# Will this change to a Trainium2 kernel pass its check?

The kernel runs 3 model parts in a row (loftr, citri, dsdec) on the 8 cores of one Trainium2 chip. It is written with Tile and Bass and kept as a source tree under src/, which a build step joins into one file. The check builds it, runs it in the instruction-level simulator with the race detector on, and compares the outputs with a reference. The source before the change passes.

## The change

~~~diff
--- a/src/citri/conv.py
+++ b/src/citri/conv.py
@@ -3,6 +3,7 @@
 from src.common.gemm import product
 BANKS = (0, 1, 7)
 def diagonals(k, n, blocks):
+    k.nc.gpsimd.wait_ge(k.act, n.act)
     for b in blocks:
         taps = k.a.vc2[:, 0:88].rearrange("p (j b) -> p j b", b=8)[:, :, b]
         k.nc.gpsimd.affine_select(out=k.a.diag[:, b], in_=spread(taps, 2, 128), compare_op=OP.is_equal, fill=0.0, base=0,
--- a/src/citri/load.py
+++ b/src/citri/load.py
@@ -8,15 +8,14 @@
 def excite(k):
     return k.a.wex[:], k.ins["citri_w_ex0"][:, :], ()
 def vectors(k):
-    consts.rows(k.nc.sync, k.small.taps, k.a.vr2, [k.ins["citri_taps0"]])
     consts.rows(k.nc.sync, k.small.citri, k.a.vr2b, [k.ins["citri_" + v] for v in ("g_a0", "b_a0", "b_up0", "b_down0", "b_sq0", "b_ex0", "ls0")])
-def taps(k, n, act):
+def taps(k, n):
     k.nc.tensor.wait_ge(k.small.taps, 16)
-    k.nc.tensor.wait_ge(k.act, act)
+    k.nc.tensor.wait_ge(k.dve, n.dve)
     return consts.turn(k, n, k.a.vr2, 88, 7, k.a.vc2[:, 0:88])
-def columns(k, n):
+def columns(k, n, bank):
     k.nc.tensor.wait_ge(k.small.citri, 112)
-    n = consts.turn(k, n, k.a.vr2b, 49, 2, k.a.vc2[:, 88:137])
+    n = consts.turn(k, n, k.a.vr2b, 49, bank, k.a.vc2[:, 88:137])
     k.nc.scalar.wait_ge(k.act, n.act)
     k.nc.scalar.mul(k.a.gl[:, 0, :], k.a.vc2[:, 129:137], 0.5).then_inc(k.act, 1)
     return n._replace(act=n.act + 1)
--- a/src/dsdec/plan.py
+++ b/src/dsdec/plan.py
@@ -1,4 +1,4 @@
-LAT, WUK, WQ, ROT, WUV, WO, WGATE, WUP, WDOWN = (10, 11, 14, 15, 24, 25), 18, 19, 26, 27, 31, 32, 36, 40
+LAT, WUK, WQ, ROT, WUV, WO, WGATE, WUP, WDOWN = (2, 11, 14, 15, 24, 25), 18, 19, 26, 27, 31, 32, 36, 40
 GATE = (
     "ident eps e2r sq sqb vc2 gl wex wuk x3f x3 x3q r3 r3c ones10 wq3 wkv qn qr turn wukT rot rotT lat4 lat5 latT4 latT5 wuv0 wdown hid2 precv yT y0o y1T "
 )
--- a/src/dsdec/vectors.py
+++ b/src/dsdec/vectors.py
@@ -6,9 +6,9 @@
     for i, name in enumerate(("dsdec_cos", "dsdec_sin")):
         for h in range(2):
             sp.dma_start(out=a.csb[32 * h:32 * h + 32, i:i + 1], in_=ins[name].rearrange("o c -> c o")).then_inc(k.small.dsdec, 16)
-def columns(k, n):
+def columns(k, n, bank):
     k.nc.tensor.wait_ge(k.small.dsdec, 112)
-    return consts.turn(k, n, k.a.vr3, 36, 7, k.a.vc3[:])
+    return consts.turn(k, n, k.a.vr3, 36, bank, k.a.vc3[:])
 def turn(k, n):
     nc, a = k.nc, k.a
     nc.gpsimd.memset(a.turn[:], 0.0).then_inc(k.pool, 1)
--- a/src/loftr/load.py
+++ b/src/loftr/load.py
@@ -1,7 +1,8 @@
 import concourse.bass as bass
 from src.citri import load as citri
 from src.common import consts, stream
-from src.dsdec import vectors as dsdec
+from src.dsdec import load as dsdec
+from src.dsdec.plan import LAT
 from src.loftr.plan import WQ
 def weights(k, *names):
     tiles = dict(w_k=k.a.wk, w_v=k.a.wv, w_q=k.a.wq, w_o=k.a.wo, w_mup=k.a.wmup, w_mdown=k.a.wmdown)
@@ -21,15 +22,15 @@
     act.wait_ge(k.dve, 2)
     bias(act, k.small.keys, 0, "b_k")
     bias(act, k.small.values, 1, "b_v")
+    consts.rows(act, k.small.taps, a.vr2, [ins["citri_taps0"]])
+    bias(act, k.small.loftr, 2, "b_q")
     sp.wait_ge(k.dve, 2)
-    bias(sp, k.small.loftr, 2, "b_q")
+    stream.run(k, WQ, weights(k, "w_q", "w_o"))
     bias(sp, k.small.loftr, 3, "b_o")
     consts.rows(sp, k.small.loftr, a.vr1b, [ins["loftr_" + v] for v in ("g_m", "b_m", "b_mup", "b_mdown")])
-    sp.wait_ge(k.small.values, 32)
-    stream.run(k, WQ, weights(k, "w_q", "w_o"))
+    stream.run(k, LAT[0], [dsdec.cache(k, 0)])
     citri.vectors(k)
-    dsdec.vectors(k)
 def columns(k, n):
     k.nc.tensor.wait_ge(k.small.loftr, 96)
-    return consts.turn(k, n, k.a.vr1b, 20, 6, k.a.vc1[:, 8:28])
+    return consts.turn(k, n, k.a.vr1b, 20, 3, k.a.vc1[:, 8:28])
 
--- a/src/loftr/oproj.py
+++ b/src/loftr/oproj.py
@@ -1,22 +1,26 @@
 from src.common import stream
 from src.loftr.config import NP, TILES
 from src.loftr.plan import WO
-def run(k, n):
-    nc, a = k.nc, k.a
-    def add(b, w, x, start=False, stop=False, cols=slice(0, NP)):
-        at = (b % 2) * NP
-        return nc.tensor.matmul(a.f32(5 + b // 2)[:, at + cols.start:at + cols.stop], w, x, start=start, stop=stop, skip_group_check=True)
+def add(k, b, w, x, start=False, stop=False, cols=slice(0, NP)):
+    at = (b % 2) * NP
+    return k.nc.tensor.matmul(k.a.f32(5 + b // 2)[:, at + cols.start:at + cols.stop], w, x, start=start, stop=stop, skip_group_check=True)
+def begin(k, n):
+    a = k.a
     for b in range(4):
         c = slice(b * 128, b * 128 + 128)
         for t, (first, m) in enumerate(TILES):
-            add(b, a.x[:m, t, c], a.ident[:m, :m], start=b % 2 == 0 and t == 0, cols=slice(first, first + m))
-        add(b, a.brow[:, 3, c], a.e0[:])
+            add(k, b, a.x[:m, t, c], a.ident[:m, :m], start=b % 2 == 0 and t == 0, cols=slice(first, first + m))
+        ins = add(k, b, a.brow[:, 3, c], a.e0[:])
+    ins.then_inc(k.pe, 1)
+    return n._replace(pe=n.pe + 1)
+def run(k, n):
+    nc, a = k.nc, k.a
     stream.wait(nc.tensor, k, WO)
     for h in range(2):
         nc.tensor.wait_ge(k.dve, n.dve - 1 + h)
         for b in range(4):
             for i in (2 * h, 2 * h + 1):
-                ins = add(b, a.wo[:, i, b * 128:b * 128 + 128], a.mixT[:, i, :], stop=i == 3)
+                ins = add(k, b, a.wo[:, i, b * 128:b * 128 + 128], a.mixT[:, i, :], stop=i == 3)
             if h and b % 2:
                 ins.then_inc(k.pe, 1)
     return n._replace(pe=n.pe + 2)
--- a/src/loftr/plan.py
+++ b/src/loftr/plan.py
@@ -1,9 +1,8 @@
-WQ, WO, WMUP, WMDOWN = 0, 1, 2, 6
+WQ, WO, WMUP, WMDOWN = 0, 1, 3, 7
 STATE = (
-    "ident ones5 ones10 ones11 e0 eps edge x vr1 vr1b brow vc1 xh st1 mv1 rs1 hT neg ek kk vv qT sn sd wk wv wq wo vr2 vr2b vc2 gl vr3 "
-    "csb "
+    "ident ones5 ones10 ones11 e0 eps edge x vr1 vr1b brow vc1 xh st1 mv1 rs1 hT neg ek kk vv qT sn sd wk wv wq wo vr2 lat0 vr2b "
 )
 DENSE = (
-    "ident e0 eps edge lat0 lat1 lat2 lat3 latT0 latT1 latT2 wuk wq3 sall sn sd qT neg mixT x brow wo x1b ones5 mu1 c1 c1q rs2 h2 gb1 vc1 wmup hid1 wmdown y0c y0o "
+    "ident eps edge vr2 vr2b gl lat0 lat1 lat2 lat3 latT0 latT1 latT2 wuk wq3 sall sn sd qT neg mixT brow wo x1b ones5 mu1 c1 c1q rs2 h2 gb1 vc1 wmup hid1 wmdown y0c y0o "
 )
 
--- a/src/loftr/query.py
+++ b/src/loftr/query.py
@@ -3,25 +3,26 @@
 from src.loftr.config import NP, SMALL
 from src.loftr.plan import WQ
 from src.common.gemm import block, product
+QUERIES = (4, 7)
 def project(k, n):
     nc, a = k.nc, k.a
     stream.wait(nc.tensor, k, WQ)
     nc.tensor.wait_ge(k.small.loftr, 96)
     for h in range(2):
         for b in (2 * h, 2 * h + 1):
-            out = a.f32(4 + h)[:, (b % 2) * NP:(b % 2) * NP + NP]
+            out = a.f32(QUERIES[h])[:, (b % 2) * NP:(b % 2) * NP + NP]
             ins = product(k, out, [(block(a.brow, 2, b), a.e0[:])] + [(block(a.wq, i, b), a.hT[:, i, 0:NP]) for i in range(4)])
         ins.then_inc(k.pe, 1)
     for h in range(2):
         nc.vector.wait_ge(k.pe, n.pe + h + 1)
-        nc.vector.tensor_scalar(a.neg[:, h, 0:2 * NP], a.f32(4 + h)[:, 0:2 * NP], 0.0, None, OP.min).then_inc(k.dve, 1)
+        nc.vector.tensor_scalar(a.neg[:, h, 0:2 * NP], a.f32(QUERIES[h])[:, 0:2 * NP], 0.0, None, OP.min).then_inc(k.dve, 1)
     for h in range(2):
         ek = a.ek[:, h, 0:2 * NP]
         nc.scalar.wait_ge(k.dve, n.dve + h + 1)
         nc.scalar.activation(out=ek, in_=a.neg[:, h, 0:2 * NP], func=AF.Exp).then_inc(k.act, 1)
         nc.vector.wait_ge(k.act, n.act + h + 1)
         out = a.qT[:, 2 * h:2 * h + 2, :].rearrange("p b c -> p (b c)")
-        nc.vector.scalar_tensor_tensor(out, a.f32(4 + h)[:, 0:2 * NP], 0.0, ek, OP.max, OP.add).then_inc(k.dve, 1)
+        nc.vector.scalar_tensor_tensor(out, a.f32(QUERIES[h])[:, 0:2 * NP], 0.0, ek, OP.max, OP.add).then_inc(k.dve, 1)
     return n._replace(pe=n.pe + 2, act=n.act + 2, dve=n.dve + 4)
 def mix(k, n):
     nc, a = k.nc, k.a
--- a/src/schedule.py
+++ b/src/schedule.py
@@ -47,9 +47,8 @@
         consts.warm(k, 5, 8)
         n = kv.state(k, n, 1, k.mark.state)
         n = query.project(k, n)
-        n = load2.taps(k, n, v.act)
-        n = load2.columns(k, n)
         n = load.columns(k, n)
+        n = oproj.begin(k, n)
         n = consts.means(k, n)
         close(k, n, "state")
     return n
@@ -63,13 +62,11 @@
     a = k.a
     with section(k, "dense", "4567", plan1.DENSE + plan2.DENSE, ("begun", 1, "h3 y0r"), ("norm3", 1, "wup", "0123")):
         stream.behind(k, 1)
-        n = vectors.columns(k, n)
         n = mlp.bias(k, n)
-        n = norm2.bias(k, n)
+        stream.run(k, plan1.WMUP, [*(x for w in load.weights(k, "w_mup", "w_mdown") for x in stream.pieces(w)), load3.cache(k, 1)])
+        n = load2.taps(k, n)
         n = conv.diagonals(k, n, range(8))
         n = down.begin(k, n)
-        stream.run(k, plan1.WMUP, [*(x for w in load.weights(k, "w_mup", "w_mdown") for x in stream.pieces(w)), *(load3.cache(k, b) for b in range(2))])
-        consts.warm(k, 5, 6)
         n = state.total(k, n)
         n = query.mix(k, n)
         n = o = oproj.run(k, n)
@@ -79,9 +76,12 @@
             return cache.turned(k, n, 1, late[1])
         n = mlp.norm(k, n, *between(k, 0, (3, 4, 0, 0)), more)
         n = mlp.up(k, n)
-        n = cache.copied(k, n, 1, late[1], late[0], alone=True)
+        n = x = cache.copied(k, n, 1, late[1], late[0], alone=True)
+        vectors.vectors(k)
         n = vectors.turn(k, n)
         n = mlp.down(k, n)
+        k.nc.tensor.wait_ge(k.dve, x.dve)
+        n = norm2.bias(k, load2.columns(k, vectors.columns(k, n, 7), 0))
         stream.run(k, plan2.WUP, [*load2.up(k), *(load3.cache(k, b) for b in range(2, 4))])
         stream.run(k, plan2.WDOWN, load2.second(k, o.pe))
         stream.run(k, plan3.WUK, [load3.keys(k), *load3.queries(k)])
~~~

## Review

The diff moves taps, columns and norm2.bias in src/schedule.py and adds a wait in diagonals of src/citri/conv.py. In which order do the sections state and dense issue their parts before the change?

~~~text
$ cat -n src/schedule.py | sed -n '1,80p'
1	from src.citri import conv, down, gate, pair, up
2	from src.citri import load as load2
3	from src.citri import norm as norm2
4	from src.citri import out as out2
5	from src.citri import plan as plan2
6	from src.common import consts, rows, stream
7	from src.common.kernel import START
8	from src.common.sections import close, section, solo
9	from src.dsdec import cache, context, final, latent, scores, vectors, weights
10	from src.dsdec import down as down3
11	from src.dsdec import load as load3
12	from src.dsdec import mlp as mlp3
13	from src.dsdec import oproj as oproj3
14	from src.dsdec import plan as plan3
15	from src.dsdec import query as query3
16	from src.loftr import kv, load, mlp, norm, oproj, out, query, state
17	from src.loftr import plan as plan1
18	def first(k):
19	    with section(k, "state", "01234567", plan1.STATE, ("state", 4, "ssend")):
20	        load.start(k)
21	        n = consts.fixed(k, START)
22	        n = kv.counts(k, state.blank(k, n))
23	        k.nc.tensor.wait_ge(k.dve, 1)
24	        consts.warm(k, 3, 38)
25	        n = g = norm.gains(k, n)
26	        consts.warm(k, 3, 8)
27	        n = s = norm.stats(k, n, 0)
28	        n = r = norm.rows(k, n, 0, s.act)
29	        consts.warm(k, 3, 24)
30	        n, ready = norm.blocks(k, n, 0, r.pe, g.act)
31	        n = s = norm.stats(k, n, 1)
32	        n = p = kv.first(k, n, 0, ready)
33	        n = u = norm.rows(k, n, 1, s.act)
34	        n = m = kv.low(k, n, 0, p.pe)
35	        n, ready = norm.blocks(k, n, 1, u.pe, g.act)
36	        n = p = kv.first(k, n, 1)
37	        n = e = kv.power(k, n, 0, m.dve)
38	        n = kv.values(k, n, 0, p.pe)
39	        k.nc.tensor.wait_ge(k.pool, 3)
40	        n = p = kv.second(k, n, ready)
41	        n = kv.keys(k, n, 0, e.act)
42	        n = kv.state(k, n, 0, k.mark.state)
43	        n = m = kv.low(k, n, 1, p.pe - 2)
44	        n = e = kv.power(k, n, 1, m.dve)
45	        n = v = kv.values(k, n, 1, p.pe)
46	        n = kv.keys(k, n, 1, e.act)
47	        consts.warm(k, 5, 8)
48	        n = kv.state(k, n, 1, k.mark.state)
49	        n = query.project(k, n)
50	        n = load2.taps(k, n, v.act)
51	        n = load2.columns(k, n)
52	        n = load.columns(k, n)
53	        n = consts.means(k, n)
54	        close(k, n, "state")
55	    return n
56	def between(k, b, bank):
57	    before = []
58	    def wait(n):
59	        before.append(n.pe)
60	        return cache.turned(k, n, b, (bank,))
61	    return wait, lambda n: cache.copied(k, n, b, (bank,), before[0], alone=True)
62	def second(k, n):
63	    a = k.a
64	    with section(k, "dense", "4567", plan1.DENSE + plan2.DENSE, ("begun", 1, "h3 y0r"), ("norm3", 1, "wup", "0123")):
65	        stream.behind(k, 1)
66	        n = vectors.columns(k, n)
67	        n = mlp.bias(k, n)
68	        n = norm2.bias(k, n)
69	        n = conv.diagonals(k, n, range(8))
70	        n = down.begin(k, n)
71	        stream.run(k, plan1.WMUP, [*(x for w in load.weights(k, "w_mup", "w_mdown") for x in stream.pieces(w)), *(load3.cache(k, b) for b in range(2))])
72	        consts.warm(k, 5, 6)
73	        n = state.total(k, n)
74	        n = query.mix(k, n)
75	        n = o = oproj.run(k, n)
76	        late = []
77	        def more(n):
78	            late.extend((n.pe, ((0, 7, n.act - 1, 0),)))
79	            return cache.turned(k, n, 1, late[1])
80	        n = mlp.norm(k, n, *between(k, 0, (3, 4, 0, 0)), more)
~~~

Those lines show the order: taps and columns run in state after query.project, while diagonals runs in dense after norm2.bias. The diff calls consts.turn at new places with new banks. Which engines does consts.turn in src/common/consts.py use, and which wait guards its copy?

~~~text
$ cat -n src/common/consts.py | sed -n '1,75p'
1	import math
2	import concourse.bass as bass
3	import numpy as np
4	from src.common import transposes
5	from src.common.ops import AF, OP
6	from src.loftr.config import EPS, EPS_MIX, NP, ROWS, SMALL
7	def fixed(k, n):
8	    nc, a = k.nc, k.a
9	    for t, v in ((a.ones5[:], 1 / 512), (a.brow[:], 0.0), (a.e0[:], 0.0)):
10	        nc.vector.memset(t, v).then_inc(k.dve, 1)
11	    nc.vector.wait_ge(k.dve, n.dve + 3)
12	    for t, v in ((a.e0[0:1, :], 1.0), *((a.eps[:, i:i + 1], v) for i, v in enumerate((EPS, EPS_MIX, EPS_MIX * SMALL, math.log(SMALL))))):
13	        nc.vector.memset(t, v).then_inc(k.dve, 1)
14	    nc.gpsimd.memset(a.ident[:], 0.0).then_inc(k.pool, 1)
15	    nc.gpsimd.wait_ge(k.pool, n.pool + 1)
16	    nc.gpsimd.affine_select(out=a.ident[:], in_=a.ident[:], compare_op=OP.not_equal, fill=1.0, base=0, pattern=[[-1, 128]], channel_multiplier=1).then_inc(k.pool, 1)
17	    nc.gpsimd.memset(a.hT[:, :, NP:], 0.0).then_inc(k.pool, 1)
18	    return n._replace(dve=n.dve + 8, pool=n.pool + 3)
19	def means(k, n):
20	    for t, v in ((k.a.ones10[:], 1 / 1024), (k.a.ones11[:], 1 / 2048)):
21	        k.nc.vector.memset(t, v).then_inc(k.dve, 1)
22	    return n._replace(dve=n.dve + 2)
23	def warm(k, bank, count):
24	    for i in range(count):
25	        k.nc.tensor.matmul(k.a.f32(bank)[:, 0:128], k.a.ones5[:], k.a.ones5[:], start=True, stop=True)
26	def edges(k, engine, pid):
27	    table = np.ones((8, 128, 4), np.float32)
28	    own = np.zeros(256, np.float32)
29	    for first, count, before, after in ROWS:
30	        own[first + before:first + count - after] = 1
31	    table[:, :, 0] = own[:128]
32	    table[:, :64, 1] = table[:, 64:, 1] = own[128:192]
33	    table[0, :, 2] = 0
34	    table[7, :, 3] = 0
35	    masks = k.nc.inline_tensor(table, name="masks")
36	    engine.dma_start(out=k.a.edge[:], in_=masks[bass.ds(pid, 1), :, :].rearrange("o p f -> (o p) f")).then_inc(k.small.edge, 16)
37	def rows(engine, sem, tile, vectors):
38	    at = 0
39	    for v in vectors:
40	        flat = v.rearrange("(r c) -> r c", c=128) if len(v.shape) == 1 else v.rearrange("j (b c) -> (j b) c", c=128)
41	        engine.dma_start(out=tile[at:at + flat.shape[0], :], in_=flat).then_inc(sem, 16)
42	        at += flat.shape[0]
43	def turn(k, n, rows, count, bank, out):
44	    nc, a = k.nc, k.a
45	    transposes.turn(k, bank, ((rows[0:count, :], 0),)).then_inc(k.pe, 1)
46	    nc.scalar.wait_ge(k.pe, n.pe + 1)
47	    nc.scalar.activation(out=out, in_=a.bf(bank)[:, 0:count], func=AF.Copy).then_inc(k.act, 1)
48	    return n._replace(pe=n.pe + 1, act=n.act + 1)
~~~

Those lines show that consts.turn transposes on PE into a bank, then the scalar engine waits for pe n.pe+1 and copies with an act increment. In which order does the rest of dense in src/schedule.py run its parts around the moved calls, and where is bank 7 used later?

~~~text
$ cat -n src/schedule.py | sed -n '80,150p'
80	        n = mlp.norm(k, n, *between(k, 0, (3, 4, 0, 0)), more)
81	        n = mlp.up(k, n)
82	        n = cache.copied(k, n, 1, late[1], late[0], alone=True)
83	        n = vectors.turn(k, n)
84	        n = mlp.down(k, n)
85	        stream.run(k, plan2.WUP, [*load2.up(k), *(load3.cache(k, b) for b in range(2, 4))])
86	        stream.run(k, plan2.WDOWN, load2.second(k, o.pe))
87	        stream.run(k, plan3.WUK, [load3.keys(k), *load3.queries(k)])
88	        down.bias(k)
89	        n, ready = conv.edges(k, n)
90	        n = conv.run(k, n, ready)
91	        c = n.pe
92	        n = vectors.blank(k, n)
93	        k.nc.gpsimd.nop().then_inc(k.mark.begun, 1)
94	        pe, one, two = [], ((4, 6, n.act + 5, 0),), []
95	        def fill(i, n):
96	            pe.append(n.pe)
97	            if i == 0:
98	                return out.copy(k, out.turn(k, n), n.pe + 2, (0,))
99	            if i == 1:
100	                return cache.turned(k, n, 2, one)
101	            if i == 2:
102	                n = cache.copied(k, n, 2, one, pe[1], alone=True)
103	                two.append((7, 4, 0, n.dve))
104	                return n
105	            k.nc.scalar.wait_ge(k.act, n.act)
106	            k.nc.scalar.nop().then_inc(k.mark.norm3, 1)
107	            k.nc.scalar.preload_act_table_set("gelu_apprx_tanh_and_others")
108	            return out.copy(k, cache.turned(k, n, 3, two), pe[0] + 2, (1, 2))
109	        n = norm2.run(k, n, c, fill)
110	        k.nc.vector.wait_ge(k.dve, n.dve)
111	        k.nc.vector.nop().then_inc(k.mark.h3, 1)
112	        k.nc.scalar.wait_ge(k.act, n.act)
113	        k.nc.scalar.nop().then_inc(k.mark.y0r, 1)
114	        close(k, n, "dense")
115	    k.tc.no_sync_barrier()
116	    return n, pe[3], two
117	def half(k, n, pe, two):
118	    with section(k, "pair", "01237", plan2.PAIR, ("gate", 3, "e2s psend", "45")):
119	        n = vectors.pad(k, n, k.a.wgate)
120	        dve = n.dve
121	        n = cache.copied(k, n, 3, two, pe)
122	        n = up.run(k, n, True, dve)
123	        n = vectors.gains(k, n, k.a.wq3, 0, 384, *(stream.landed(k, plan3.WQ + i) for i in range(stream.PIECES)))
124	        before = n.act
125	        stream.behind(k, 2)
126	        stream.run(k, plan2.WEX, [load2.excite(k)])
127	        load3.latent(k)
128	        n = up.run(k, n, False, free=[before - 3 + b for b in range(4)], between=down.rows(k, n, before))
129	        n = n._replace(pe=n.pe + 1)
130	        n = gate.sums(k, n, k.mark.gate)
131	        m, act = n, n.act
132	        n = down.partial(k, n, range(1), act)
133	        n = gate.squeeze(k, n, k.mark.gate)
134	        n = vectors.gains(k, n, k.a.wkv, 0, 72, (k.small.latent, 16))
135	        n = down.partial(k, n, range(1, 8), act)
136	        close(k, n, "pair")
137	    return n
138	def third(k, n):
139	    a = k.a
140	    with section(k, "gate", "01234567", plan3.GATE, ("kvs", 1, "kvs"), ("qs", 2, "qs y1r")):
141	        stream.behind(k, 3)
142	        stream.run(k, plan3.LAT[4], load3.third(k))
143	        t = cache.turn_keys(k, n, 5)
144	        n = gate.excite(k, t, lambda n: cache.copy_keys(k, n, 5, t.pe))
145	        n = down.own(k, n, range(5))
146	        n = gate.forward(k, n)
147	        n = q = query3.project(k, n)
148	        n = query3.absorb(k, n, q, k.mark.qs, k.mark.kvs)
149	        n = w = down.own(k, n, range(5, 8))
150	        k.nc.tensor.wait_ge(k.mark.qs, 2)
~~~

Those lines show vectors.turn before mlp.down and a later use of bank 7 (in two) behind conv.run, and they show nothing of where tiles lie. The section lists in the diff drop vc2, gl, vr3, csb, e0 and x; which lists carry those tiles, and which lines name their placement?

~~~text
$ grep -rnE '\b(vr2|vr2b|vc2|gl|vr3|csb|e0|diag|lat0|vc3|brow)\b' src
src/citri/down.py:15:    k.nc.sync.dma_start(out=k.a.brow[0:1, 0:2, :].rearrange("o i c -> o (i c)"), in_=k.ins["citri_b_down0"].rearrange("(o c) -> o c", o=1)).then_inc(k.small.bdown, 16)
src/citri/down.py:30:                nc.tensor.matmul(out[i], a.brow[:, i // 4, i % 4 * 128:i % 4 * 128 + 128], a.pat[:], start=i == 0, stop=False, skip_group_check=True)
src/citri/down.py:45:        bias = a.vc2[:, at:at + 1]
src/citri/down.py:63:        k.nc.scalar.mul(k.a.yT[:, o, :], k.a.f32(6 + o // 4)[:, o % 4 * 128:o % 4 * 128 + 128], k.a.gl[:, 2, o:o + 1]).then_inc(k.act, 1)
src/citri/down.py:69:        k.nc.vector.scalar_tensor_tensor(a.y1T[:, o, :], a.precv[:, o, :], a.gl[:, 2, o:o + 1], a.y0o[:, o % 4, :], OP.mult, OP.add).then_inc(k.dve, 1)
src/citri/norm.py:24:    return norms.scale(k, n, act, a.c2, a.rs3[:], a.h3, 128, a.vc2, [VEC["g_a"] + b for b in ORDER])
src/citri/norm.py:27:    bias = k.a.vc2[:, VEC["b_a"]:VEC["b_a"] + 8].rearrange("p (h q) -> p q h", h=2)
src/citri/gate.py:33:    nc.scalar.activation(out=a.sqb[:], in_=a.sq[:, 0:1], func=AF.Relu, scale=1 / 1024, bias=a.vc2[:, VEC["b_sq"]:VEC["b_sq"] + 1]).then_inc(k.act, 1)
src/citri/gate.py:45:    nc.vector.tensor_tensor(a.gl[:, 1, :], a.f32(4)[:, 0:8], a.vc2[:, VEC["b_ex"]:VEC["b_ex"] + 8], OP.add).then_inc(k.dve, 1)
src/citri/gate.py:47:    nc.scalar.activation(out=a.gl[:, 1, :], in_=a.gl[:, 1, :], func=AF.Tanh, scale=0.5).then_inc(k.act, 1)
src/citri/gate.py:50:    nc.vector.scalar_tensor_tensor(a.gl[:, 2, :], a.gl[:, 1, :], 1.0, a.gl[:, 0, :], OP.add, OP.mult).then_inc(k.dve, 1)
src/citri/gate.py:58:    nc.vector.tensor_tensor(a.x3f[:], a.x3f[:], spread(a.gl[:, 2, :], 2, 48), OP.mult).then_inc(k.dve, 1)
src/citri/plan.py:3:    "ones10 vc2 diag wdown wsq vr3 vc3 csb cs turn ub mu2 c2 c2q rs3 pat qs qpad whose "
src/citri/plan.py:6:    "brow pat y0o gb2 h3 h3p hid2 vc2 wup wdown wsq ysb wgate latT3 vc3 wq3 wkv wex "
src/citri/conv.py:7:        taps = k.a.vc2[:, 0:88].rearrange("p (j b) -> p j b", b=8)[:, :, b]
src/citri/conv.py:8:        k.nc.gpsimd.affine_select(out=k.a.diag[:, b], in_=spread(taps, 2, 128), compare_op=OP.is_equal, fill=0.0, base=0,
src/citri/conv.py:30:        ins = product(k, out, ((a.diag[:, b, j, :], a.y0c[:, b % 4, FIRST + j:FIRST + j + CONV_N]) for j in range(TAPS)))
src/citri/up.py:21:            nc.vector.tensor_tensor(a.gb2[:, o:o + 1], out[:, 128:129], a.vc2[:, at:at + 1], OP.add).then_inc(k.dve, 1)
src/citri/load.py:11:    consts.rows(k.nc.sync, k.small.taps, k.a.vr2, [k.ins["citri_taps0"]])
src/citri/load.py:12:    consts.rows(k.nc.sync, k.small.citri, k.a.vr2b, [k.ins["citri_" + v] for v in ("g_a0", "b_a0", "b_up0", "b_down0", "b_sq0", "b_ex0", "ls0")])
src/citri/load.py:16:    return consts.turn(k, n, k.a.vr2, 88, 7, k.a.vc2[:, 0:88])
src/citri/load.py:19:    n = consts.turn(k, n, k.a.vr2b, 49, 2, k.a.vc2[:, 88:137])
src/citri/load.py:21:    k.nc.scalar.mul(k.a.gl[:, 0, :], k.a.vc2[:, 129:137], 0.5).then_inc(k.act, 1)
src/common/arena.py:15:    ("e0", [128, 184], BF), ("edge", [128, 4], F32), ("eps", [128, 4], F32), ("brow", [128, 4, 512], BF),
src/common/arena.py:16:    ("vr1", [8, 128], BF), ("vr1b", [20, 128], BF), ("vc1", [128, 28], F32), ("vr2", [88, 128], BF), ("vr2b", [57, 128], BF), ("vc2", [128, 145], F32),
src/common/arena.py:17:    ("vr3", [36, 128], BF), ("vc3", [128, 36], F32), ("turn", [64, 64], BF),
src/common/arena.py:18:    ("whose", [96, 2, 6], BF), ("cs", [64, 2], F32), ("csb", [64, 2], BF),
src/common/arena.py:32:    ("e2s", [128, 121], BF), ("e2r", [128, 8, 121], BF), ("sq", [128, 4], F32), ("sqb", [128, 1], BF), ("gl", [128, 3, 8], F32),
src/common/arena.py:56:DIAG = [("diag", [128, 8, 11, 128], BF)]
src/common/arena.py:84:    g = put("diag", f, DIAG)
src/common/consts.py:9:    for t, v in ((a.ones5[:], 1 / 512), (a.brow[:], 0.0), (a.e0[:], 0.0)):
src/common/consts.py:12:    for t, v in ((a.e0[0:1, :], 1.0), *((a.eps[:, i:i + 1], v) for i, v in enumerate((EPS, EPS_MIX, EPS_MIX * SMALL, math.log(SMALL))))):
src/loftr/query.py:13:            ins = product(k, out, [(block(a.brow, 2, b), a.e0[:])] + [(block(a.wq, i, b), a.hT[:, i, 0:NP]) for i in range(4)])
src/loftr/kv.py:10:    pieces = [(a.e0[:, 0:128], a.brow[:, i, :], (sem, 32))] + [(a.hT[:, b, 0:128], w[:, b, :], *ready[b:b + 1]) for b in range(4)]
src/loftr/kv.py:20:                x, y = (a.hT[:, j - 1, at:at + SPLIT], w[:, j - 1, cols]) if j else (a.e0[:, 0:SPLIT], a.brow[:, i, cols])
src/loftr/plan.py:3:    "ident ones5 ones10 ones11 e0 eps edge x vr1 vr1b brow vc1 xh st1 mv1 rs1 hT neg ek kk vv qT sn sd wk wv wq wo vr2 vr2b vc2 gl vr3 "
src/loftr/plan.py:4:    "csb "
src/loftr/plan.py:7:    "ident e0 eps edge lat0 lat1 lat2 lat3 latT0 latT1 latT2 wuk wq3 sall sn sd qT neg mixT x brow wo x1b ones5 mu1 c1 c1q rs2 h2 gb1 vc1 wmup hid1 wmdown y0c y0o "
src/loftr/load.py:13:        engine.dma_start(out=a.brow[0:1, i, :], in_=ins["loftr_" + name].rearrange("(o c) -> o c", o=1)).then_inc(sem, 16)
src/loftr/oproj.py:13:        add(b, a.brow[:, 3, c], a.e0[:])
(50 lines in all)
~~~

Those lines show no offsets and are cut at 40 of 50, but src/common/arena.py lines 15 to 18, 32, 56 and 84 name the placement. Since lat0 now arrives in state, diag waits for taps in dense, and e0, x, vr2 and vc2 change lists, which tiles does the arena place on the same bytes?

~~~text
$ cat -n src/common/arena.py | sed -n '8,87p'
8	        for n in shape[1:]:
9	            size *= n
10	        out[name] = (base, shape, dtype)
11	        base += -(-size // 32) * 32
12	    return out, base
13	CONST = [
14	    ("ident", [128, 128], BF), ("ones5", [128, 128], BF), ("ones10", [128, 128], BF), ("ones11", [128, 128], BF),
15	    ("e0", [128, 184], BF), ("edge", [128, 4], F32), ("eps", [128, 4], F32), ("brow", [128, 4, 512], BF),
16	    ("vr1", [8, 128], BF), ("vr1b", [20, 128], BF), ("vc1", [128, 28], F32), ("vr2", [88, 128], BF), ("vr2b", [57, 128], BF), ("vc2", [128, 145], F32),
17	    ("vr3", [36, 128], BF), ("vc3", [128, 36], F32), ("turn", [64, 64], BF),
18	    ("whose", [96, 2, 6], BF), ("cs", [64, 2], F32), ("csb", [64, 2], BF),
19	]
20	ACT1 = [
21	    ("x", [128, 2, 512], BF), ("xh", [128, 2, 512], BF), ("st1", [128, 2, 6], F32), ("mv1", [128, 2, 2], F32), ("rs1", [128, 2], F32),
22	    ("hT", [128, 4, 192], BF), ("neg", [128, 2, 512], F32), ("ek", [128, 2, 512], BF), ("kk", [128, 2, 512], BF), ("vv", [128, 2, 4, 129], BF),
23	    ("ssend", [128, 4, 65], BF), ("sall", [128, 8, 260], BF), ("sn", [128, 4, 128], BF), ("sd", [128, 4, 128], BF),
24	    ("qT", [128, 4, 184], BF), ("mixT", [128, 4, 184], BF), ("x1b", [128, 4, 184], BF), ("c1", [128, 4, 184], BF), ("c1q", [128, 4, 184], BF),
25	    ("mu1", [128, 184], F32), ("rs2", [128, 184], F32), ("h2", [128, 4, 185], BF), ("gb1", [128, 8], F32), ("hid1", [128, 8, 184], BF),
26	]
27	KEEP = [("y0c", [128, 4, 184], BF), ("y0o", [128, 4, 128], BF), ("y0r", [128, 2, 512], BF)]
28	ACT2 = [
29	    ("ub", [128, 8, 128], BF), ("c2", [128, 8, 128], BF), ("c2q", [128, 8, 128], BF), ("mu2", [128, 128], F32), ("rs3", [128, 128], F32),
30	    ("h3", [128, 8, 129], BF), ("gb2", [128, 8], F32), ("h3p", [128, 8, 129], BF),
31	    ("hid2", [128, 8, 2, 132], BF), ("pat", [128, 14], BF), ("precv", [128, 8, 128], BF), ("yT", [128, 8, 128], BF), ("ysb", [128, 8], BF),
32	    ("e2s", [128, 121], BF), ("e2r", [128, 8, 121], BF), ("sq", [128, 4], F32), ("sqb", [128, 1], BF), ("gl", [128, 3, 8], F32),
33	    ("y1T", [128, 8, 128], BF), ("y1r", [128, 1024], BF),
34	]
35	ACT3 = [
36	    ("x3f", [128, 8, 48], F32), ("x3", [128, 8, 48], BF), ("x3q", [128, 8, 48], BF), ("r3", [128, 48], F32), ("r3c", [48, 1], F32),
37	    ("qn", [128, 2, 48], BF), ("qr", [64, 2, 48], BF), ("qs", [128, 8, 10, 6], BF), ("qall", [128, 8, 10, 6], BF), ("qpad", [128, 5, 6, 32], BF),
38	    ("kvs", [48, 72], BF), ("kvall", [6, 8, 72], BF), ("latn", [6, 512], BF), ("lsq", [128, 24], BF), ("newg", [128, 4, 6], F32), ("lrs", [128, 6], F32), ("krt", [64, 6], BF),
39	    ("newT", [128, 5, 6], BF), ("P", [96, 2, 512], BF), ("smx", [96, 2, 6], F32), ("sown", [96, 2, 3], F32), ("snew", [96, 2], F32), ("dg", [96, 2, 96], BF), ("PT", [128, 2, 4, 96], BF), ("pn", [96, 2, 6], BF), ("PTn", [6, 2, 96], BF), ("ctxT", [128, 4, 96], BF),
40	    ("y2T", [128, 16, 48], BF), *((f"y2r{q}", [48, 512], BF) for q in range(4)), ("rotT", [64, 6, 512], BF),
41	]
42	PSEND = [("psend", [128, 8, 128], BF)]
43	ACT3B = [
44	    ("mixs", [128, 16, 6], BF), ("mixall", [128, 8, 96], BF), ("os", [128, 2, 48], BF), ("oall", [128, 8, 96], BF),
45	    ("xn", [128, 16, 48], F32), ("xnq", [128, 16, 48], BF), ("xg2", [128, 16, 48], BF), ("r4", [128, 48], F32),
46	    ("gt", [128, 3, 48], F32), ("tt", [128, 3, 48], F32), ("ut", [128, 3, 48], F32), ("hid3", [128, 3, 48], BF), ("fs", [128, 96], BF),
47	]
48	W1 = [("wk", [128, 4, 512], BF), ("wv", [128, 4, 512], BF), ("wq", [128, 4, 512], BF), ("wo", [128, 4, 512], BF)]
49	W1B = [("wdown", [128, 8, 1024], BF)]
50	W1C = [("wupg", [128, 16, 384], BF)]
51	W2 = [("wmup", [128, 4, 1024], BF), ("wmdown", [128, 8, 512], BF)]
52	W2B = [("wgate", [128, 16, 384], BF), ("hidall", [128, 8, 144], BF), ("fall", [128, 8, 96], BF)]
53	W3 = [("wup", [128, 8, 1024], BF)]
54	W3B = [(f"wuv{b}", [128, 2048], BF) for b in range(4)]
55	W4 = [(f"latT{b}", [128, 4, 512], BF) for b in range(3)]
56	DIAG = [("diag", [128, 8, 11, 128], BF)]
57	DIAGB = [*((f"latT{b}", [128, 4, 512], BF) for b in range(3, 6)), ("wo3", [128, 16, 256], BF)]
58	LATE = [("wdown3", [128, 24, 256], BF)]
59	OWN = [("wq3", [128, 16, 384], BF), ("wsq", [128, 8, 128], BF), ("wex", [128, 1024], BF), *((f"lat{b}", [128, 4, 512], BF) for b in range(6)),
60	       ("rot", [128, 6, 4, 64], BF),
61	       ("wkv", [128, 16, 72], BF), ("wuk", [128, 4, 2, 128], BF), ("wukT", [128, 2, 512], BF)]
62	def plan():
63	    spots, marks = {}, {}
64	    def put(mark, base, items, room=None):
65	        got, end = lay(base, *items)
66	        assert room is None or end <= base + room, (mark, end - base, room)
67	        spots.update(got)
68	        marks[mark] = end
69	        return end
70	    a = put("const", BASE, CONST)
71	    b = max(put("act1", a, ACT1), put("act3", a, ACT3))
72	    c = put("keep", b, KEEP)
73	    d = put("act2", c, ACT2)
74	    put("psend", spots["c2"][0], PSEND, 2048)
75	    put("act3b", c, ACT3B, 12832)
76	    e = put("w1", d, W1)
77	    put("w1b", d, W1B, e - d)
78	    put("w1c", d, W1C, e - d)
79	    f = put("w2", e, W2)
80	    put("w2b", e, W2B, f - e)
81	    h = put("w3", f, W3)
82	    put("w3b", f, W3B, h - f)
83	    f = put("w4", h, W4)
84	    g = put("diag", f, DIAG)
85	    put("diagb", f, DIAGB, g - f)
86	    put("own", g, OWN)
87	    put("late", g, LATE, 12288)
~~~

The arena gives every const tile its own bytes; late lies on wq3 at g, and lat0 begins at g + 16384, past the 12288 bytes of late. So the memory question turns to streams, since the diff renumbers lat0 to piece 2, WMUP to 3 and WMDOWN to 7. Which engine, semaphore and behind rule does src/common/stream.py use for pieces?

~~~text
$ cat -n src/common/stream.py | sed -n '1,60p'
1	from src.common.kernel import RING
2	def run(k, first, loads):
3	    sp = k.nc.sync
4	    for i, (out, src, credits) in enumerate(loads, first):
5	        if i >= RING:
6	            sp.wait_ge(k.ring[i % RING], 16 * (i // RING))
7	        for sem, value in credits:
8	            sp.wait_ge(sem, value)
9	        sp.dma_start(out=out, in_=src).then_inc(k.ring[i % RING], 16)
10	PIECES = 4
11	def pieces(load):
12	    out, src, credits = load
13	    m = out.shape[1] // PIECES
14	    return [(out[:, i * m:i * m + m], src[:, i * m:i * m + m], () if i else credits) for i in range(PIECES)]
15	def landed(k, i):
16	    return k.ring[i % RING], 16 * (i // RING + 1)
17	def wait(engine, k, i, count=1):
18	    for j in range(count):
19	        engine.wait_ge(*landed(k, i + j))
20	def release(k):
21	    k.tc.no_sync_barrier()
22	    k.nc.gpsimd.nop().then_inc(k.go, 1)
23	    k.tc.no_sync_barrier()
24	def behind(k, i):
25	    k.nc.sync.wait_ge(k.go, i)
~~~

Those lines show every stream piece on nc.sync in ring order, and lat0 follows WO at piece 2. In src/schedule.py line 50 the old taps waited for v.act, from kv.values, before it wrote bank 7, and project now writes 7, begin 5 and 6, columns 3. Which engines read those banks in kv, and which wait follows on PE?

~~~text
$ cat -n src/loftr/kv.py | sed -n '1,80p'
1	from src.common.ops import AF, OP
2	from src.loftr.config import SPLIT, TILES
3	from src.common.gemm import product
4	KEYS, VALUES = (2, 3), (6, 7)
5	WIDTH = (512, 256)
6	def weights(k, i):
7	    return ((k.a.wk, k.small.keys), (k.a.wv, k.small.values))[i]
8	def first(k, n, i, ready=()):
9	    a, (w, sem) = k.a, weights(k, i)
10	    pieces = [(a.e0[:, 0:128], a.brow[:, i, :], (sem, 32))] + [(a.hT[:, b, 0:128], w[:, b, :], *ready[b:b + 1]) for b in range(4)]
11	    product(k, a.f32((KEYS, VALUES)[i][0]), pieces).then_inc(k.pe, 1)
12	    return n._replace(pe=n.pe + 1)
13	def second(k, n, ready):
14	    a, at = k.a, TILES[1][0]
15	    for i in range(2):
16	        w, _ = weights(k, i)
17	        for j in range(5):
18	            for h in range(2):
19	                out, cols = a.f32((KEYS, VALUES)[i][1])[SPLIT * h:SPLIT * h + SPLIT, 0:256], slice(256 * h, 256 * h + 256)
20	                x, y = (a.hT[:, j - 1, at:at + SPLIT], w[:, j - 1, cols]) if j else (a.e0[:, 0:SPLIT], a.brow[:, i, cols])
21	                ins = product(k, out, [(x, y, *(ready[j - 1:j] if j and i == h == 0 else ()))], start=j == 0, stop=j == 4)
22	                if j == 4:
23	                    ins.then_inc(k.pe, 1)
24	    return n._replace(pe=n.pe + 4)
25	def counts(k, n):
26	    k.nc.gpsimd.wait_ge(k.small.edge, 16)
27	    for t, groups in enumerate((4, 2)):
28	        k.nc.gpsimd.tensor_copy(k.a.vv[:, t, 0:groups, 64:65], k.a.edge[:, t:t + 1].unsqueeze(1).broadcast_to([128, groups, 1])).then_inc(k.pool, 1)
29	    return n._replace(pool=n.pool + 2)
30	def low(k, n, t, pe):
31	    k.nc.vector.wait_ge(k.pe, pe)
32	    k.nc.vector.tensor_scalar(k.a.neg[:, t, 0:WIDTH[t]], k.a.f32(KEYS[t])[:, 0:WIDTH[t]], 0.0, None, OP.min).then_inc(k.dve, 1)
33	    return n._replace(dve=n.dve + 1)
34	def power(k, n, t, dve):
35	    k.nc.scalar.wait_ge(k.dve, dve)
36	    k.nc.scalar.activation(out=k.a.ek[:, t, 0:WIDTH[t]], in_=k.a.neg[:, t, 0:WIDTH[t]], func=AF.Exp).then_inc(k.act, 1)
37	    return n._replace(act=n.act + 1)
38	def keys(k, n, t, act):
39	    k.nc.vector.wait_ge(k.act, act)
40	    w = slice(0, WIDTH[t])
41	    k.nc.vector.scalar_tensor_tensor(k.a.kk[:, t, w], k.a.f32(KEYS[t])[:, w], 0.0, k.a.ek[:, t, w], OP.max, OP.add).then_inc(k.dve, 1)
42	    return n._replace(dve=n.dve + 1)
43	def values(k, n, t, pe):
44	    nc, a, groups = k.nc, k.a, WIDTH[t] // 128
45	    v = a.f32(VALUES[t])[:, 0:WIDTH[t]].rearrange("p (g c) -> p g c", g=groups)
46	    nc.scalar.wait_ge(k.pe, pe)
47	    nc.scalar.wait_ge(k.small.edge, 16)
48	    for out, src in ((slice(0, 64), slice(0, 64)), (slice(65, 129), slice(64, 128))):
49	        nc.scalar.activation(out=a.vv[:, t, 0:groups, out], in_=v[:, :, src], func=AF.Copy, scale=a.edge[:, t:t + 1]).then_inc(k.act, 1)
50	    return n._replace(act=n.act + 2)
51	def state(k, n, t, mark):
52	    nc, a = k.nc, k.a
53	    for sem, value in ((k.dve, n.dve), (k.act, n.act), (k.pool, n.pool)):
54	        nc.tensor.wait_ge(sem, value)
55	    for h in range(2):
56	        for i in range(2):
57	            g, rows = (2 * h + i, slice(0, 128)) if t == 0 else (i, slice(SPLIT * h, SPLIT * h + SPLIT))
58	            out = a.f32(h)[:, i * 129:i * 129 + 129]
59	            ins = product(k, out, [(a.kk[rows, t, g * 128:g * 128 + 128], a.vv[rows, t, g, :])], start=t == i == 0, stop=t == 1, shared=True)
60	        if t == 0:
61	            continue
62	        ins.then_inc(k.pe, 1)
63	        p = a.f32(h)[:, 0:258].rearrange("p (g c) -> p g c", g=2)
64	        nc.scalar.wait_ge(k.pe, n.pe + h + 1)
65	        nc.scalar.activation(out=a.ssend[0:64, 2 * h:2 * h + 2, :], in_=p[0:64, :, 0:65], func=AF.Copy).then_inc(mark, 1)
66	        nc.vector.wait_ge(k.pe, n.pe + h + 1)
67	        nc.vector.tensor_copy(a.ssend[64:128, 2 * h:2 * h + 2, :], p[64:128, :, 64:129]).then_inc(mark, 1)
68	    return n._replace(pe=n.pe + 2 * t)
~~~

kv.state lines 53-54 make PE wait for the full dve, act and pool counts before project, begin and columns, so the kv readers of banks 2, 3, 6 and 7 are done. Bank 0 and bank 7 take new transposes just ahead of conv.run. Which waits do diagonals, edges and run in src/citri/conv.py hold for them and for diag?

~~~text
$ cat -n src/citri/conv.py | sed -n '1,50p'
1	from src.citri.config import CONV_N, FIRST, ORDER, OWN_IN, OWN_OUT, TAPS
2	from src.common.ops import OP, spread
3	from src.common.gemm import product
4	BANKS = (0, 1, 7)
5	def diagonals(k, n, blocks):
6	    for b in blocks:
7	        taps = k.a.vc2[:, 0:88].rearrange("p (j b) -> p j b", b=8)[:, :, b]
8	        k.nc.gpsimd.affine_select(out=k.a.diag[:, b], in_=spread(taps, 2, 128), compare_op=OP.is_equal, fill=0.0, base=0,
9	                                  pattern=[[0, TAPS], [-1, 128]], channel_multiplier=1).then_inc(k.pool, 1)
10	    return n._replace(pool=n.pool + len(blocks))
11	def edges(k, n):
12	    nc, a = k.nc, k.a
13	    early, late = (128, 6, 2), (122, 6, 3)
14	    for engine, sem, h, (first, m, e) in ((nc.gpsimd, k.pool, 0, early), (nc.gpsimd, k.pool, 0, late), (nc.vector, k.dve, 1, early), (nc.gpsimd, k.pool, 1, late)):
15	        cols = a.y0c[:, 2 * h:2 * h + 2, first:first + m]
16	        engine.wait_ge(*((k.act, n.act) if h else (k.dve, n.dve)))
17	        engine.tensor_scalar(cols, cols, a.edge[:, e:e + 1], None, OP.mult).then_inc(sem, 1)
18	    at = 0
19	    for first, m in OWN_IN:
20	        nc.gpsimd.tensor_copy(a.y0o[:, :, at:at + m], a.y0c[:, :, first:first + m]).then_inc(k.pool, 1)
21	        at += m
22	    ready = (((k.pool, n.pool + 2),), ((k.pool, n.pool + 3), (k.dve, n.dve + 1)))
23	    return n._replace(dve=n.dve + 1, pool=n.pool + 5), ready
24	def run(k, n, ready):
25	    nc, a = k.nc, k.a
26	    for s, b in enumerate(ORDER):
27	        for sem, value in ready[s // 4] if s % 4 == 0 else ():
28	            nc.tensor.wait_ge(sem, value)
29	        out = a.f32(BANKS[s // 3])[:, (s % 3) * CONV_N:(s % 3 + 1) * CONV_N]
30	        ins = product(k, out, ((a.diag[:, b, j, :], a.y0c[:, b % 4, FIRST + j:FIRST + j + CONV_N]) for j in range(TAPS)))
31	        if s in (2, 5, 7):
32	            ins.then_inc(k.pe, 1)
33	            n = n._replace(pe=n.pe + 1)
34	    return n
35	def parts(a, i):
36	    out, at, m = [], 0, (3, 3, 2)[i]
37	    bank = a.f32(BANKS[i])[:, 0:m * CONV_N].rearrange("p (b c) -> p b c", b=m)
38	    for first, n in OWN_OUT:
39	        out.append((bank[:, :, first:first + n], slice(3 * i, 3 * i + m), slice(at, at + n), m))
40	        at += n
41	    return out
~~~

conv.run opens bank 0 at s=0 after pool n.pool+2, which edges gives after dve n.dve; the act count is held from s=4 on, ahead of bank 7. The bank 0 copy of columns is on the scalar engine, and norm2.bias is the last step before edges that returns counts. On which engine, behind which wait, does bias in src/citri/norm.py run?

~~~text
$ cat -n src/citri/norm.py | sed -n '1,50p'
1	from src.citri import conv
2	from src.citri.config import ORDER, VEC
3	from src.common import consts, norms
4	def run(k, n, pe, fill):
5	    nc, a = k.nc, k.a
6	    for i, (engine, copy, sem) in enumerate(((nc.scalar, nc.scalar.copy, k.act), (nc.vector, nc.vector.tensor_copy, k.dve), (nc.scalar, nc.scalar.copy, k.act))):
7	        engine.wait_ge(k.pe, pe - 2 + i)
8	        for src, b, c, m in conv.parts(a, i):
9	            copy(a.ub[:, b, c], src).then_inc(sem, 1)
10	    n = u = n._replace(act=n.act + 4, dve=n.dve + 2)
11	    n = fill(0, n)
12	    nc.tensor.wait_ge(k.act, u.act)
13	    nc.tensor.wait_ge(k.dve, u.dve)
14	    n = norms.mean(k, n, a.ones10[:], 2, 128, [a.ub[:, b, :] for b in range(8)], a.mu2[:])
15	    n = fill(1, n)
16	    spans = (slice(0, 3), slice(3, 6), slice(6, 8))
17	    n = norms.center(k, n, [(src, a.c2[:, b, c], a.mu2[:, c], m) for i in range(3) for src, b, c, m in conv.parts(a, i)],
18	                     [(a.c2[:, s, :], a.c2q[:, s, :], 2 * i + 2) for i, s in enumerate(spans)])
19	    squares = n.act
20	    n = fill(2, n)
21	    n = norms.deviation(k, n, a.ones10[:], 3, 128, [(a.c2q[:, b, :], squares - 2 + b // 3) for b in range(8)], a.eps[:, 1:2], a.rs3[:])
22	    act = n.act
23	    n = fill(3, n)
24	    return norms.scale(k, n, act, a.c2, a.rs3[:], a.h3, 128, a.vc2, [VEC["g_a"] + b for b in ORDER])
25	def bias(k, n):
26	    k.nc.vector.wait_ge(k.act, n.act)
27	    bias = k.a.vc2[:, VEC["b_a"]:VEC["b_a"] + 8].rearrange("p (h q) -> p q h", h=2)
28	    k.nc.vector.tensor_copy(k.a.h3[:, :, 128].rearrange("p (q h) -> p q h", h=2), bias).then_inc(k.dve, 1)
29	    return n._replace(dve=n.dve + 1)
~~~

bias runs on vector, waits for act n.act and raises dve, which edges on gpsimd waits for, so bank 0 is guarded ahead of conv.run. schedule.py puts columns on banks 7 and 0 right after mlp.down, behind a PE wait for x.dve and their own PE waits for small.dsdec and small.citri. Which banks do bias, norm, up and down of src/loftr/mlp.py use, and with which readers?

~~~text
$ cat -n src/loftr/mlp.py | sed -n '1,75p'
1	from src.common import consts, norms, stream
2	from src.common.ops import AF, OP
3	from src.loftr.config import NP, VEC
4	from src.loftr.plan import WMDOWN, WMUP
5	from src.common.gemm import block, product
6	def norm(k, n, wait, filled, more):
7	    nc, a = k.nc, k.a
8	    half = [a.f32(5 + h)[:, 0:2 * NP].rearrange("p (b c) -> p b c", b=2) for h in range(2)]
9	    nc.vector.wait_ge(k.pe, n.pe - 1)
10	    nc.vector.tensor_copy(a.x1b[:, 0:2, :], half[0]).then_inc(k.dve, 1)
11	    nc.scalar.wait_ge(k.pe, n.pe)
12	    nc.scalar.copy(a.x1b[:, 2:4, :], half[1]).then_inc(k.act, 1)
13	    n = n._replace(act=n.act + 1, dve=n.dve + 1)
14	    consts.warm(k, 1, 6)
15	    nc.tensor.wait_ge(k.act, n.act)
16	    nc.tensor.wait_ge(k.dve, n.dve)
17	    n = norms.mean(k, n, a.ones5[:], 7, NP, [a.x1b[:, b, :] for b in range(4)], a.mu1[:])
18	    n = wait(n)
19	    n = norms.center(k, n, [(half[h], a.c1[:, 2 * h:2 * h + 2, :], a.mu1[:], 2) for h in range(2)],
20	                     [(a.c1[:, 2 * h:2 * h + 2, :], a.c1q[:, 2 * h:2 * h + 2, :], h + 1) for h in range(2)])
21	    n = filled(n)
22	    n = norms.deviation(k, n, a.ones5[:], 0, NP, [(a.c1q[:, b, :], n.act - 1 + b // 2) for b in range(4)], a.eps[:, 0:1], a.rs2[:])
23	    n = more(n)
24	    return norms.scale(k, n, n.act, a.c1, a.rs2[:], a.h2, NP, a.vc1, [VEC["g_m"] + b for b in range(4)])
25	def bias(k, n):
26	    k.nc.vector.wait_ge(k.act, n.act)
27	    k.nc.vector.tensor_copy(k.a.h2[:, :, NP:NP + 1], k.a.vc1[:, VEC["b_m"]:VEC["b_m"] + 4].unsqueeze(2)).then_inc(k.dve, 1)
28	    return n._replace(dve=n.dve + 1)
29	def up(k, n):
30	    nc, a = k.nc, k.a
31	    stream.wait(nc.tensor, k, WMUP, stream.PIECES)
32	    for o in range(8):
33	        out = a.f32(1 + o % 4)
34	        if o >= 4:
35	            nc.tensor.wait_ge(k.act, n.act + o - 3)
36	        product(k, out[:, 0:NP + 1], ((block(a.wmup, i, o), a.h2[:, i, :], *[(k.dve, n.dve - 3 + i)] * (o == 0)) for i in range(4))).then_inc(k.pe, 1)
37	        at = VEC["b_mup"] + o
38	        nc.vector.wait_ge(k.pe, n.pe + o + 1)
39	        nc.vector.tensor_tensor(a.gb1[:, o:o + 1], out[:, NP:NP + 1], a.vc1[:, at:at + 1], OP.add).then_inc(k.dve, 1)
40	        nc.scalar.wait_ge(k.dve, n.dve + o + 1)
41	        nc.scalar.activation(out=a.hid1[:, o, :], in_=out[:, 0:NP], func=AF.Gelu_apprx_tanh, bias=a.gb1[:, o:o + 1]).then_inc(k.act, 1)
42	    return n._replace(pe=n.pe + 8, act=n.act + 8, dve=n.dve + 8)
43	def down(k, n):
44	    nc, a = k.nc, k.a
45	    stream.wait(nc.tensor, k, WMDOWN, stream.PIECES)
46	    nc.scalar.preload_act_table_set("natural_log_exp_and_others")
47	    for o in range(4):
48	        at = (o % 2) * NP
49	        out = a.f32(5 + o // 2)[:, at:at + NP]
50	        ins = product(k, out, ((block(a.wmdown, i, o), a.hid1[:, i, :], *[(k.act, n.act - 7 + i)] * (o == 0)) for i in range(8)), start=False, shared=True)
51	        if o % 2:
52	            ins.then_inc(k.pe, 1)
53	    for o in range(4):
54	        src = a.f32(5 + o // 2)[:, (o % 2) * NP:(o % 2) * NP + NP]
55	        bias = a.vc1[:, VEC["b_mdown"] + o:VEC["b_mdown"] + o + 1]
56	        (nc.vector, nc.scalar)[o // 2].wait_ge(k.pe, n.pe + o // 2 + 1)
57	        if o < 2:
58	            nc.vector.tensor_scalar(a.y0c[:, o, :], src, bias, None, OP.add).then_inc(k.dve, 1)
59	        else:
60	            nc.scalar.activation(out=a.y0c[:, o, :], in_=src, func=AF.Identity, bias=bias).then_inc(k.act, 1)
61	    return n._replace(pe=n.pe + 2, act=n.act + 2, dve=n.dve + 2)
~~~

mlp.down uses banks 5 and 6 with start=False, up uses 1 to 4, and norm uses 7 and 0, reads 5 and 6 and warms 1. Open from the diff and schedule.py: whether vectors.turn reads csb ahead of the small.dsdec wait, whether x.dve covers late, and whether down.begin, total or mix touch 5, 6. Which lines name those?

~~~text
$ grep -rnE 'csb|small\.dsdec|alone|bf\(|def (begin|total|mix|turned|copied)\(|matmul\(|f32\((4|5|6|7|h|i|b|bank)\b' src
src/citri/down.py:8:def begin(k, n):
src/citri/down.py:22:            ins = nc.tensor.matmul(out[o], block(a.wdown, i, o), a.hid2[:, i, :, NEXT.start:SUM + 1:2], start=False, stop=i == 7, skip_group_check=True)
src/citri/down.py:30:                nc.tensor.matmul(out[i], a.brow[:, i // 4, i % 4 * 128:i % 4 * 128 + 128], a.pat[:], start=i == 0, stop=False, skip_group_check=True)
src/citri/down.py:55:        ins = product(k, k.a.f32(6 + o // 4)[:, o % 4 * 128:o % 4 * 128 + 128], ((block(k.a.wdown, i, o), k.a.hid2[:, i, 0, 0:128]) for i in range(8)))
src/citri/down.py:63:        k.nc.scalar.mul(k.a.yT[:, o, :], k.a.f32(6 + o // 4)[:, o % 4 * 128:o % 4 * 128 + 128], k.a.gl[:, 2, o:o + 1]).then_inc(k.act, 1)
src/citri/gate.py:22:    out = a.f32(4)[:, 0:1]
src/citri/gate.py:42:        ins = nc.tensor.matmul(a.f32(4)[:, o:o + 1], a.wex[:, o * 128:o * 128 + 128], a.sqb[:], start=True, stop=True)
src/citri/gate.py:45:    nc.vector.tensor_tensor(a.gl[:, 1, :], a.f32(4)[:, 0:8], a.vc2[:, VEC["b_ex"]:VEC["b_ex"] + 8], OP.add).then_inc(k.dve, 1)
src/citri/plan.py:3:    "ones10 vc2 diag wdown wsq vr3 vc3 csb cs turn ub mu2 c2 c2q rs3 pat qs qpad whose "
src/citri/out.py:5:        ins = nc.tensor.transpose(a.bf(6)[:, b * 128:b * 128 + 128], a.y1T[:, b, :], a.ident[:])
src/citri/out.py:8:    nc.scalar.copy(a.y1r[:], a.bf(6)).then_inc(mark, 1)
src/schedule.py:61:    return wait, lambda n: cache.copied(k, n, b, (bank,), before[0], alone=True)
src/schedule.py:82:        n = cache.copied(k, n, 1, late[1], late[0], alone=True)
src/schedule.py:102:                n = cache.copied(k, n, 2, one, pe[1], alone=True)
src/common/arena.py:18:    ("whose", [96, 2, 6], BF), ("cs", [64, 2], F32), ("csb", [64, 2], BF),
src/common/arena.py:103:    def bf(self, i):
src/common/gemm.py:6:        ins = k.nc.tensor.matmul(out, w, x, start=start and i == 0, stop=stop and i == len(pieces) - 1, skip_group_check=shared)
src/common/consts.py:25:        k.nc.tensor.matmul(k.a.f32(bank)[:, 0:128], k.a.ones5[:], k.a.ones5[:], start=True, stop=True)
src/common/consts.py:47:    nc.scalar.activation(out=out, in_=a.bf(bank)[:, 0:count], func=AF.Copy).then_inc(k.act, 1)
src/common/transposes.py:4:        ins = k.nc.tensor.transpose(k.a.bf(bank)[0:m, at:at + n], src, k.a.ident[0:n, 0:n])
src/common/norms.py:5:    out = k.a.f32(bank)[:, 0:width]
src/common/norms.py:21:    out = k.a.f32(bank)[:, 0:width]
src/loftr/norm.py:37:        src = a.bf(4 * t + b // 2)[:, b % 2 * 128:b % 2 * 128 + m]
src/loftr/query.py:12:            out = a.f32(4 + h)[:, (b % 2) * NP:(b % 2) * NP + NP]
src/loftr/query.py:17:        nc.vector.tensor_scalar(a.neg[:, h, 0:2 * NP], a.f32(4 + h)[:, 0:2 * NP], 0.0, None, OP.min).then_inc(k.dve, 1)
src/loftr/query.py:24:        nc.vector.scalar_tensor_tensor(out, a.f32(4 + h)[:, 0:2 * NP], 0.0, ek, OP.max, OP.add).then_inc(k.dve, 1)
src/loftr/query.py:26:def mix(k, n):
src/loftr/query.py:34:                ins = nc.tensor.matmul(a.f32(bank + h)[:, (g % 2) * NP:(g % 2) * NP + NP], w[:, g, :], a.qT[:, g, :], start=True, stop=True)
src/loftr/kv.py:58:            out = a.f32(h)[:, i * 129:i * 129 + 129]
src/loftr/kv.py:63:        p = a.f32(h)[:, 0:258].rearrange("p (g c) -> p g c", g=2)
src/loftr/mlp.py:8:    half = [a.f32(5 + h)[:, 0:2 * NP].rearrange("p (b c) -> p b c", b=2) for h in range(2)]
src/loftr/mlp.py:49:        out = a.f32(5 + o // 2)[:, at:at + NP]
src/loftr/mlp.py:54:        src = a.f32(5 + o // 2)[:, (o % 2) * NP:(o % 2) * NP + NP]
src/loftr/state.py:10:def total(k, n):
src/loftr/plan.py:4:    "csb "
src/loftr/out.py:15:        k.nc.scalar.copy(k.a.y0r[row:row + m, min(i, 1), :], k.a.bf(bank)[:m, at:at + 512]).then_inc(k.act, 1)
src/loftr/oproj.py:8:        return nc.tensor.matmul(a.f32(5 + b // 2)[:, at + cols.start:at + cols.stop], w, x, start=start, stop=stop, skip_group_check=True)
src/dsdec/latent.py:12:    nc.scalar.activation(out=a.lsq[:], in_=a.bf(0)[:, 0:24], func=AF.Square).then_inc(k.act, 1)
src/dsdec/latent.py:14:    lat = a.bf(0)[:, 0:24].rearrange("p (c b) -> p c b", c=4)
src/dsdec/latent.py:16:    nc.vector.tensor_copy(a.krt[:], a.bf(0)[0:64, 24:30]).then_inc(k.dve, 1)
(76 lines in all)
~~~

The lines show bank uses only in part and stop before src/dsdec/vectors.py; schedule.py 102-103 reopens bank 4 under dve alone after an alone copy, so alone copies likely run on vector. After the diff vectors.turn stands ahead of the small.dsdec wait of columns. Does turn read vr3, csb, cs or vc3, and behind which waits?

~~~text
$ cat -n src/dsdec/vectors.py | sed -n '1,50p'
1	from src.common import consts
2	from src.common.ops import OP
3	def vectors(k):
4	    a, ins, sp = k.a, k.ins, k.nc.sync
5	    consts.rows(sp, k.small.dsdec, a.vr3, [ins["dsdec_" + v] for v in ("g_a", "g_m", "g_c")])
6	    for i, name in enumerate(("dsdec_cos", "dsdec_sin")):
7	        for h in range(2):
8	            sp.dma_start(out=a.csb[32 * h:32 * h + 32, i:i + 1], in_=ins[name].rearrange("o c -> c o")).then_inc(k.small.dsdec, 16)
9	def columns(k, n):
10	    k.nc.tensor.wait_ge(k.small.dsdec, 112)
11	    return consts.turn(k, n, k.a.vr3, 36, 7, k.a.vc3[:])
12	def turn(k, n):
13	    nc, a = k.nc, k.a
14	    nc.gpsimd.memset(a.turn[:], 0.0).then_inc(k.pool, 1)
15	    for i, (base, fill) in enumerate(((-32, 1.0), (32, -1.0))):
16	        nc.gpsimd.wait_ge(k.pool, n.pool + i + 1)
17	        nc.gpsimd.affine_select(out=a.turn[:], in_=a.turn[:], compare_op=OP.not_equal, fill=fill, base=base, pattern=[[1, 64]],
18	                                channel_multiplier=-1).then_inc(k.pool, 1)
19	    nc.vector.wait_ge(k.small.dsdec, 112)
20	    nc.vector.tensor_copy(a.cs[:], a.csb[:]).then_inc(k.dve, 1)
21	    nc.vector.wait_ge(k.dve, n.dve + 1)
22	    nc.vector.wait_ge(k.pool, n.pool + 3)
23	    nc.vector.tensor_scalar(a.turn[:], a.turn[:], a.cs[:, 1:2], None, OP.mult).then_inc(k.dve, 1)
24	    nc.vector.wait_ge(k.dve, n.dve + 2)
25	    nc.vector.scalar_tensor_tensor(a.turn[:], a.ident[0:64, 0:64], a.cs[:, 0:1], a.turn[:], OP.mult, OP.add).then_inc(k.dve, 1)
26	    return n._replace(dve=n.dve + 3, pool=n.pool + 3)
27	def blank(k, n):
28	    a = k.a
29	    for t in (a.qs[:], a.qpad[:]):
30	        k.nc.gpsimd.memset(t, 0.0).then_inc(k.pool, 1)
31	    k.nc.vector.memset(a.whose[:], 0.0).then_inc(k.dve, 1)
32	    k.nc.vector.wait_ge(k.dve, n.dve + 1)
33	    for t in range(2):
34	        for i in range(3):
35	            k.nc.vector.memset(a.whose[32 * i:32 * i + 32, t, 3 * t + i:3 * t + i + 1], 1.0).then_inc(k.dve, 1)
36	    return n._replace(dve=n.dve + 7, pool=n.pool + 2)
37	def pad(k, n, w):
38	    k.nc.gpsimd.memset(w[:, :, 352:384], 0.0).then_inc(k.pool, 1)
39	    return n._replace(pool=n.pool + 1)
40	def gains(k, n, w, first, width, *ready):
41	    for sem, value in ready:
42	        k.nc.vector.wait_ge(sem, value)
43	    for i in range(16):
44	        k.nc.vector.tensor_scalar(w[:, i, 0:width], w[:, i, 0:width], k.a.vc3[:, first + i:first + i + 1], None, OP.mult).then_inc(k.dve, 1)
45	    return n._replace(dve=n.dve + 16)
~~~

turn in src/dsdec/vectors.py copies csb only after vector waits for small.dsdec 112 at line 19, so the moved columns take no wait from it. Not read: the bodies of src/dsdec/cache.py, src/loftr/state.py and the bank list of query.mix; these stay open. Does the whole check pass on the changed kernel?

## Verdict

1. The change puts taps, columns and the dsdec vectors into dense, the input and bias part of the output projection into state, and lat0 at piece 2.
2. Memory: arena.py 13-19 gives const tiles their own bytes; lat0 in own (line 86) begins at g + 16384, past the 12288 bytes of late (line 87). Stream pieces stay in order on nc.sync.
3. Banks 7, 5, 6 and 3 in state: kv.py 53-54 makes PE wait for the full dve, act and pool counts first, so the old v.act wait is replaced.
4. Taps on bank 7: PE waits for n.dve, after the readers in project. The copy to vc2 raises act, and gpsimd now waits for n.act before affine_select reads it. mlp.py 15 orders bank 7 before norms.mean.
5. Columns on banks 7 and 0, the heaviest risk: conv.py 24-30 opens bank 0 on pool n.pool+2 only, which follows dve n.dve. norm.py 26-29 makes vector wait for act n.act before raising that dve, so the scalar copy is done. Bank 7 follows likewise.
6. csb: vectors.py 19 waits for small.dsdec 112 itself; nc.sync issues those loads before it.
7. Open: late's copy under x.dve (schedule.py 102-103 suggests vector alone), the banks of total and mix, and accumulation across the section border (bank contents cross at schedule.py 108 and 121). These weigh as likely safe.

Forecast: passes.

## The check

~~~text
tile_stack_loftr_citri_dsdec.py: 49 modules, 1730 lines
Relative error of output 0 in the simulator: 2.717e-03
Relative error of output 1 in the simulator: 4.004e-03
Relative error of output 2 in the simulator: 4.572e-03
1 passed
~~~

## What the pass rests on

The check passed with relative errors of at most 4.572e-03, so the change holds. vc2 columns 0 to 88 are now written by the scalar engine in dense just ahead of diagonals, and the diff adds one gpsimd wait there. Does the kernel fail when that wait alone is taken away, and by which message?

The wait for act n.act at the head of diagonals in src/citri/conv.py is on gpsimd and guards its reads of vc2 columns 0 to 88 against the scalar copy in consts.turn, which load2.taps now issues in dense just before. The source before the change ran taps in state. Without the wait, nothing read so far orders gpsimd after that copy, and gpsimd likely reaches affine_select before PE has transposed vr2 into bank 7. The read should then find unwritten bytes of vc2, or the race detector should name the pair.

~~~diff
--- a/src/citri/conv.py
+++ b/src/citri/conv.py
@@ -3,7 +3,6 @@
 from src.common.gemm import product
 BANKS = (0, 1, 7)
 def diagonals(k, n, blocks):
-    k.nc.gpsimd.wait_ge(k.act, n.act)
     for b in blocks:
         taps = k.a.vc2[:, 0:88].rearrange("p (j b) -> p j b", b=8)[:, :, b]
         k.nc.gpsimd.affine_select(out=k.a.diag[:, b], in_=spread(taps, 2, 128), compare_op=OP.is_equal, fill=0.0, base=0,
~~~

The check should fail in the run at affine_select of diagonals on gpsimd, most likely as a read of uninitialized bytes of vc2, else as a data race with the scalar copy of taps.

~~~text
tile_stack_loftr_citri_dsdec.py: 49 modules, 1729 lines
E   concourse.bass_interp.WorkerRaceCondition: Worker process crashed during simulation: 2 (exit code 1), 5 (exit code 1)
E   Worker 5 raised bass_rust.RaceCondition: Single-core race (core 4)
E   READ(timed_kernel/vc2_107) without proper synchronization with prior op WRITE(timed_kernel/vc2_107) which is Activation instruction #27, but this READ is only synchronized with Activation instructions through #23.
E   Prior Instruction I-606 : ACT Activation wait:S[fin_state]>=4 out=[dt.float32@timed_kernel/vc2_107_set:[[145, 128], [1, 88]]] in=[dt.bfloat16@bank7_set:[[1024, 128], [1, 88]], 0, 1, 0] func=ActivationFunctionType.Copy  update:S[at_act]++1 layer=timed_kernel
E   Current Instruction I-607 :  PL TensorScalarAffineSelect out=[dt.bfloat16@timed_kernel/diag_227_set:[[11264, 128], [1, 1408]]] in=[R[Pool_zero], dt.float32@timed_kernel/vc2_107_set:[[145, 128], [8, 11], [0, 128]]] base=0 pattern=[[0, 11], [-1, 128]] channel_multiplier=1 compare_op=AluOpType.is_equal fill_value=nan  update:S[at_pool]++1 layer=timed_kernel
E   Prior WRITE AP: PhysicalAccessPattern(ap=[[145, 128], [1, 88]], offset=0, dtype=dt.float32, dynamic_ap_info=None, memref='timed_kernel/vc2_107', memsetref='timed_kernel/vc2_107_set', shape_register=None, bass_ap=None)
E   Current READ AP: PhysicalAccessPattern(ap=[[145, 128], [8, 11], [0, 128]], offset=0, dtype=dt.float32, dynamic_ap_info=None, memref='timed_kernel/vc2_107', memsetref='timed_kernel/vc2_107_set', shape_register=None, bass_ap=None)
E   Shadow view of prior WRITE:259
E   Shadow view of current READ:263
E   Prior Instruction Traceback:
E     File "test_sim_stack_loftr_citri_dsdec.py", line 1161, in test_tile_stack_loftr_citri_dsdec
E       _rtest()
E     File "test_sim_stack_loftr_citri_dsdec.py", line 867, in test_tile_stack_loftr_citri_dsdec
E       _ret = tile_stack_loftr_citri_dsdec_kernel(tc, ins, outs)
E     File "src/main.py:9, in tile_stack_loftr_citri_dsdec_kernel
E       schedule__run(common_kernel__Kernel(tc, ins, outs))
E     File "src/schedule.py:202, in schedule__run
E       n, *two = schedule__second(k, n)
E     File "src/schedule.py:67, in schedule__second
E       n = citri_load__taps(k, n)
E     File "src/citri/load.py:15, in citri_load__taps
E       return common_consts__turn(k, n, k.a.vr2, 88, 7, k.a.vc2[:, 0:88])
E     File "src/common/consts.py:47, in common_consts__turn
E       nc.scalar.activation(out=out, in_=a.bf(bank)[:, 0:count], func=common_ops__AF.Copy).then_inc(k.act, 1)
E   Current Instruction Traceback:
E     File "test_sim_stack_loftr_citri_dsdec.py", line 1161, in test_tile_stack_loftr_citri_dsdec
E       _rtest()
E     File "test_sim_stack_loftr_citri_dsdec.py", line 867, in test_tile_stack_loftr_citri_dsdec
E       _ret = tile_stack_loftr_citri_dsdec_kernel(tc, ins, outs)
E     File "src/main.py:9, in tile_stack_loftr_citri_dsdec_kernel
E       schedule__run(common_kernel__Kernel(tc, ins, outs))
E     File "src/schedule.py:202, in schedule__run
E       n, *two = schedule__second(k, n)
E     File "src/schedule.py:68, in schedule__second
E       n = citri_conv__diagonals(k, n, range(8))
E     File "src/citri/conv.py:8, in citri_conv__diagonals
E       k.nc.gpsimd.affine_select(out=k.a.diag[:, b], in_=common_ops__spread(taps, 2, 128), compare_op=common_ops__OP.is_equal, fill=0.0, base=0,
E   caused by RuntimeError: in instruction I-607: OpDebugInfo(OpDebugInfoData { op_name: None, tensorizer_id: None, filename: Some("tile_stack_loftr_citri_dsdec.py"), lineno: Some(183), bass_funcname: Some("citri_conv__diagonals"), kernel_name: Some("test_tile_stack_loftr_citri_dsdec:timed_kernel"), 
E   (The other workers' errors are in this exception's `raised`, and on stderr.)
1 failed
~~~

## Why

In the changed kernel, load2.taps runs in dense right before conv.diagonals. consts.turn (src/common/consts.py) copies bank 7 to vc2 on the scalar engine and raises act; diagonals (src/citri/conv.py) makes gpsimd wait for act n.act before affine_select reads vc2. With that wait alone removed, the run ended in a RaceCondition on vc2: the read was synchronized with Activation instructions through #23 only, while the write was #27. The runs do not isolate the guards of the other moved calls, such as those of banks 0 and 3 to 7. To carry away: with taps in dense, the vc2 read passed behind the wait on the copy's act count and failed without it, while the earlier source, with taps in state, passed without that wait.

Read before the verdict: src/schedule.py:1-80, src/common/consts.py:1-75, src/schedule.py:80-150, src/common/arena.py:8-87, src/common/stream.py:1-60, src/loftr/kv.py:1-80, src/citri/conv.py:1-50, src/citri/norm.py:1-50, src/loftr/mlp.py:1-75, src/dsdec/vectors.py:1-50.
